# Will this change to a Trainium2 kernel pass its check?

The kernel runs 3 model parts in a row (lintf, moonenc, read2) on the 8 cores of one Trainium2 chip. It is written with Tile and Bass and kept as a source tree under src/, which a build step joins into one file. The check builds it, runs it in the instruction-level simulator with the race detector on, and compares the outputs with a reference. The source before the change passes.

## The change

~~~diff
--- a/src/lintf/merge.py
+++ b/src/lintf/merge.py
@@ -34,15 +34,14 @@
     act.wait_ge(K.vec, 3)
     vectors.out(act, c.cols[:, C.B_UP : C.B_UP + 4], up, 1, 4).then_inc(K.vec, 1)
     vectors.out(act, c.cols[: MC.KP, MC.GAIN : MC.GAIN + 16], gains, 4, MC.KB).then_inc(K.vec, 1)
-def sums(K, g):
+def sums(K, g, n):
     pe, L, M = K.pe, K.l, K.lm
     pe.wait_ge(M.land_mix[g], 16)
-    if g == 0:
-        for n in ("wo0", "wo1"):
-            pe.wait_ge(K.ring[N["l." + n] % RING], 16 * (N["l." + n] // RING + 1))
-    for n, out in enumerate(halves(K, g)):
-        at = slice(512 * n, 512 * n + 512)
-        mm.chain(pe, out, [(L.mixA[:, r, : ROWS[g]], L.wo[:, r, at]) for r in range(8)], start=False).then_inc(M.pe3, 1)
+    if g == n == 0:
+        for w in ("wo0", "wo1"):
+            pe.wait_ge(K.ring[N["l." + w] % RING], 16 * (N["l." + w] // RING + 1))
+    at = slice(512 * n, 512 * n + 512)
+    mm.chain(pe, halves(K, g)[n], [(L.mixA[:, r, : ROWS[g]], L.wo[:, r, at]) for r in range(8)], start=False).then_inc(M.pe3, 1)
 def moments(K, g, n):
     dve, pool, L, M, rows, dv0 = K.dve, K.pool, K.l, K.lm, ROWS[g], g * DV
     st, mv = L.st[:rows, g], L.mv[:rows, g]
@@ -75,17 +74,15 @@
     if g == 0:
         pe.wait_ge(M.dv1, DONE[1]["q"])
     x = L.xh2[:rows].rearrange("p (c j) -> p j c", j=8)
-    split = 5 if g == 0 else 8
-    for n, blocks in enumerate((range(split), range(split, 8))):
-        if blocks:
-            out = banks.half(K.pairs, n)
-            mm.turn(pe, K.c.ident, [(out[:, (j % split) * rows : (j % split + 1) * rows], x[:, j, :]) for j in blocks]).then_inc(M.pe3, 1)
+    for n, blocks in enumerate((range(5), range(5, 8))):
+        out = banks.half(K.pairs, n)
+        mm.turn(pe, K.c.ident, [(out[:, (j % 5) * rows : (j % 5 + 1) * rows], x[:, j, :]) for j in blocks]).then_inc(M.pe3, 1)
     for j in range(8):
-        at = (j % split) * rows + rows - 48
-        src = banks.half(K.pairs, j // split)[:, at : at + 48].rearrange("p (i r) -> p i r", r=16)
+        at = (j % 5) * rows + rows - 48
+        src = banks.half(K.pairs, j // 5)[:, at : at + 48].rearrange("p (i r) -> p i r", r=16)
         gain, bias = c[:, C.G_M[j] : C.G_M[j] + 1], c[:, C.B_M[j] : C.B_M[j] + 1]
         dst = L.h2[:, 3 * g : 3 * g + 3, j, :]
-        if j < split:
+        if j < 5:
             dve.wait_ge(M.pe3, g * PE + 3)
             dve.tensor_scalar(dst, src, gain, bias, OP.mult, OP.add).then_inc(M.dv3, 1)
         else:
@@ -97,8 +94,8 @@
         K.act.activation(K.l.x2[:, 512 * n : 512 * n + 512], src, AF.Copy).then_inc(K.lm.ac3, 1)
 def spread(K, g):
     pool, L, M = K.pool, K.l, K.lm
-    pool.wait_ge(M.dv3, (10, 23)[g])
-    pool.wait_ge(M.ac3, AC)
+    pool.wait_ge(M.dv3, (g + 1) * DV)
+    pool.wait_ge(M.ac3, (g + 1) * AC)
     for p in (2 * g, 2 * g + 1):
         i, n = C.PIECES[p]
         dst = L.h2A[:, 1024 * i : 1024 * (i + n)].rearrange("p (s f) -> p s f", s=8)
--- a/src/lintf/mlp.py
+++ b/src/lintf/mlp.py
@@ -31,7 +31,7 @@
     if i == 0:
         pe.wait_ge(K.ring[N["l.wd"] % RING], 16 * (N["l.wd"] // RING + 1))
     pe.wait_ge(M.hid, 4 * sum(first <= i for first, _ in C.PIECES))
-    for semaphore, count in (((M.ac2, 2 * mix.AC),), ((M.ac3, merge.AC),), ((M.pd, 1),), ((M.pa, 1),), ((M.pd, 2),), ((M.dv3, 23),))[i]:
+    for semaphore, count in (((M.ac2, 2 * mix.AC),), ((M.ac3, 2 * merge.AC),), ((M.pd, 1),), ((M.pa, 1),), ((M.pd, 2),), ((M.dv3, 2 * merge.DV),))[i]:
         pe.wait_ge(semaphore, count)
     acc = banks.bank(K.pairs, DOWN[i])[:, : C.NEXT]
     mm.chain(pe, acc, [(L.hid[:, m, i * P : (i + 1) * P], L.wd[:, m, : C.NEXT]) for m in range(4)]).then_inc(M.dn, 1)
@@ -51,7 +51,7 @@
 def bias(K):
     pe, M, c = K.pe, K.lm, K.c
     pe.wait_ge(K.ring[N["l.b_mdown"] % RING], 16 * (N["l.b_mdown"] // RING + 1))
-    pe.wait_ge(M.ac3, 7)
+    pe.wait_ge(M.ac3, 2 * merge.AC + 2)
     row = slice(C.ROW_D, C.ROW_D + 1)
     mm.chain(pe, banks.bank(K.pairs, 2)[:96, : C.NEXT], [(c.ones[row, :96], c.rows[row, : C.NEXT])], stop=False)
 def total(K, p):
@@ -65,7 +65,7 @@
         m.then_inc(M.sm, 1)
 def result(K):
     dve, L, M = K.dve, K.l, K.lm
-    dve.wait_ge(M.ac3, 7)
+    dve.wait_ge(M.ac3, 2 * merge.AC + 2)
     dve.wait_ge(M.sm, 1)
     dve.tensor_tensor(L.y[:, : C.NEXT], banks.bank(K.pairs, 2)[:96, : C.NEXT], L.x2[:, : C.NEXT], OP.add).then_inc(M.y, 1)
 
--- a/src/lintf/program.py
+++ b/src/lintf/program.py
@@ -42,49 +42,47 @@
     spin(3, 2)
     mix.turned(K, 0)
     merge.columns(K)
-    spin(6, 8)
+    merge.residual(K, 0)
+    spin(6, 4)
 def crossed(K, spin):
-    project.sums(K, 1, "k")
-    project.elu_act(K, 1, "k")
-    project.sums(K, 1, "q")
-    project.elu_dve(K, 1, "k")
-    project.elu_act(K, 1, "q")
-    merge.residual(K, 0)
-    merge.sums(K, 0)
+    for n in "kq":
+        project.sums(K, 1, n)
+        project.elu_act(K, 1, n)
+        project.elu_dve(K, 1, n)
+    project.sums(K, 1, "v")
+    project.v_out(K, 1)
+    merge.sums(K, 0, 0)
     merge.moments(K, 0, 0)
-    project.elu_dve(K, 1, "q")
     mix.turned_k(K, 1)
     mix.scores(K, 1)
+    for h in range(2):
+        mix.masked(K, 1, h)
+    merge.sums(K, 0, 1)
     merge.moments(K, 0, 1)
-    mix.masked(K, 1, 0)
-    project.sums(K, 1, "v")
+    mix.states(K, 1)
     merge.normed(K, 0)
-    project.v_out(K, 1)
-    mix.masked(K, 1, 1)
-    merge.turned(K, 0)
-    merge.spread(K, 0)
-    mix.states(K, 1)
     mix.outputs(K, 1)
     mix.divided(K, 1)
+    merge.turned(K, 0)
     mix.turned(K, 1)
+    merge.spread(K, 0)
     K.act.preload_act_table(AF.Gelu_apprx_tanh)
-    spin(1, 8)
+    merge.residual(K, 1)
+    spin(4, 9)
 def last(K):
-    mlp.up(K, 0)
-    mlp.up(K, 1)
-    merge.residual(K, 1)
-    merge.sums(K, 1)
     for n in range(2):
+        merge.sums(K, 1, n)
         merge.moments(K, 1, n)
-    merge.normed(K, 1)
-    mlp.up(K, 2)
-    mlp.down(K, 0)
+    for g in range(3):
+        mlp.up(K, g)
+        if g == 1:
+            merge.normed(K, 1)
     merge.turned(K, 1)
     merge.spread(K, 1)
     mlp.up(K, 3)
     merge.kept(K)
-    mlp.down(K, 1)
-    mlp.down(K, 2)
+    for i in range(3):
+        mlp.down(K, i)
     tables(K)
     moonenc.prepare(K)
     mlp.send(K, 0)
--- a/src/order.py
+++ b/src/order.py
@@ -2,9 +2,8 @@
 REST = (
     "l.x0", "l.x1", "l.x2", "l.g_a", "l.b_a", "l.g_m", "l.b_m", "l.b_k", "l.b_q", "l.wk", "l.wq", "l.wv", "l.b_v", "l.wo0", "l.wo1",
     "l.b_mup", "m.g_a0", "m.g_m0", "m.g_a1", "m.g_m1", "l.b_o", "l.b_mdown", "m.b_dn",
-    ("lm", "land_mix0", 16), ("lm", "out_mix0", 16), "l.wu", "l.wd",
-    ("lm", "land_mix1", 16), ("lm", "out_mix1", 16), "r.tab0", "m.wq0",
-    ("lm", "land_h3", 16), ("lm", "out_h", 64), "m.wk0", "m.wv0", "m.up0", "m.b_up0",
+    ("lm", "land_mix0", 16), ("lm", "out_mix0", 16), "l.wu", "l.wd", "m.up0", "m.b_up0",
+    ("lm", "land_mix1", 16), ("lm", "out_mix1", 16), "r.tab0", "m.wq0", "m.wk0", "m.wv0",
     ("lm", "land_p2", 16), ("lm", "out_p", 48), "m.wo0", "r.tab1",
     ("mm", "land_qkv0", 16), ("mm", "out_qkv0", 32), "m.dn0", "m.wq1", "m.wk1", "m.wv1",
     ("mm", "land_mix0", 16), ("mm", "out_mix0", 16), "r.tab2", ("mm", "peC", 3), "m.wo1", ("mm", "peC", 8), "m.up1", "m.b_up1",
~~~

## Review

Nothing has been printed yet beyond the change itself, which reworks src/lintf/merge.py, src/lintf/mlp.py, src/lintf/program.py and src/order.py. What do the present functions of src/lintf/merge.py wait for and increment, and which banks do they use?

~~~text
$ cat -n src/lintf/merge.py | sed -n '1,80p'
1	from src.common import banks, exchange, mm, norm, vectors
2	from src.common.names import AF, OP
3	from src.common.stream import RING
4	from src.lintf import config as C
5	from src.lintf import mix
6	from src.lintf.project import DONE
7	from src.moonenc import config as MC
8	from src.order import N
9	ROWS, SUMS = (48, 96), (4, 2)
10	PE, DV, AC = 4, 10, 4
11	def halves(K, g):
12	    return [banks.bank(K.pairs, SUMS[g] + n)[: ROWS[g], :] for n in range(2)]
13	def residual(K, g):
14	    pe, L, M, c, rows = K.pe, K.l, K.lm, K.c, ROWS[g]
15	    if g == 0:
16	        pe.wait_ge(M.ac2, mix.AC)
17	        pe.wait_ge(M.dv2, mix.DV)
18	        for n in ("xo", "b_o"):
19	            pe.wait_ge(K.ring[N["l." + n] % RING], 16 * (N["l." + n] // RING + 1))
20	    else:
21	        pe.wait_ge(M.dv2, mix.DV + 2)
22	    for n, out in enumerate(halves(K, g)):
23	        at = slice(512 * n, 512 * n + 512)
24	        pairs = [(c.ones[0:1, :rows], c.rows[C.ROW_O : C.ROW_O + 1, at]), (c.ident[:96, :rows], L.xo[:, at])]
25	        mm.chain(pe, out, pairs, stop=False)
26	def columns(K):
27	    pe, act, c = K.pe, K.act, K.c
28	    for n in ("l.b_mup", "m.g_a0", "m.g_m0", "m.g_a1", "m.g_m1"):
29	        pe.wait_ge(K.ring[N[n] % RING], 16 * (N[n] // RING + 1))
30	    pe.wait_ge(K.lm.dv2, 2)
31	    up, gains = banks.half(K.pairs, 2)[:, :8], banks.half(K.pairs, 3)[: MC.KP, :16]
32	    vectors.turn(pe, c, up, C.VEC_UP, 1, 512, 4)
33	    vectors.turn(pe, c, gains, MC.VEC, 4, MC.D, MC.KB).then_inc(K.vec, 1)
34	    act.wait_ge(K.vec, 3)
35	    vectors.out(act, c.cols[:, C.B_UP : C.B_UP + 4], up, 1, 4).then_inc(K.vec, 1)
36	    vectors.out(act, c.cols[: MC.KP, MC.GAIN : MC.GAIN + 16], gains, 4, MC.KB).then_inc(K.vec, 1)
37	def sums(K, g):
38	    pe, L, M = K.pe, K.l, K.lm
39	    pe.wait_ge(M.land_mix[g], 16)
40	    if g == 0:
41	        for n in ("wo0", "wo1"):
42	            pe.wait_ge(K.ring[N["l." + n] % RING], 16 * (N["l." + n] // RING + 1))
43	    for n, out in enumerate(halves(K, g)):
44	        at = slice(512 * n, 512 * n + 512)
45	        mm.chain(pe, out, [(L.mixA[:, r, : ROWS[g]], L.wo[:, r, at]) for r in range(8)], start=False).then_inc(M.pe3, 1)
46	def moments(K, g, n):
47	    dve, pool, L, M, rows, dv0 = K.dve, K.pool, K.l, K.lm, ROWS[g], g * DV
48	    st, mv = L.st[:rows, g], L.mv[:rows, g]
49	    dve.wait_ge(M.pe3, g * PE + 1 + n)
50	    last = norm.moments(dve, st[:, n : n + 1], halves(K, g)[n], 512)
51	    if n == 0:
52	        return
53	    last.then_inc(M.dv3, 1)
54	    dve.wait_ge(M.dv3, dv0 + 1)
55	    dve.bn_aggr(mv, st).then_inc(M.dv3, 1)
56	    dve.wait_ge(M.dv3, dv0 + 2)
57	    dve.tensor_scalar(mv[:, 1:2], mv[:, 1:2], C.EPS, None, OP.add).then_inc(M.dv3, 1)
58	    pool.wait_ge(M.dv3, dv0 + 3)
59	    norm.inverse(pool, L.rstd[:rows, g : g + 1], mv[:, 1:2], K.c.half[:rows]).then_inc(M.po3, 1)
60	def normed(K, g):
61	    dve, act, L, M, rows, dv0 = K.dve, K.act, K.l, K.lm, ROWS[g], g * DV
62	    half, mean, rstd, nmr = halves(K, g), L.mv[:rows, g, 0:1], L.rstd[:rows, g : g + 1], L.nmr[:rows, g : g + 1]
63	    dve.wait_ge(M.po3, g + 1)
64	    norm.minus(dve, nmr, mean, rstd).then_inc(M.dv3, 1)
65	    if g:
66	        for e in (dve, act):
67	            e.wait_ge(M.pe3, PE)
68	    norm.center(dve, L.xh2[:rows, :512], half[0], mean, rstd).then_inc(M.dv3, 1)
69	    act.wait_ge(M.dv3, dv0 + 4)
70	    norm.center_act(act, L.xh2[:rows, 512:], half[1], nmr, rstd).then_inc(M.ac3, 1)
71	def turned(K, g):
72	    pe, act, dve, L, M, c, rows = K.pe, K.act, K.dve, K.l, K.lm, K.c.cols, ROWS[g]
73	    pe.wait_ge(M.dv3, g * DV + 5)
74	    pe.wait_ge(M.ac3, g * AC + 1)
75	    if g == 0:
76	        pe.wait_ge(M.dv1, DONE[1]["q"])
77	    x = L.xh2[:rows].rearrange("p (c j) -> p j c", j=8)
78	    split = 5 if g == 0 else 8
79	    for n, blocks in enumerate((range(split), range(split, 8))):
80	        if blocks:
~~~

The lines showed that halves uses bank 4 and 5 for group 0 and bank 2 and 3 for group 1, and that turned waits on dv3 and ac3. How do the rest of turned, kept and spread count dv3 and ac3?

~~~text
$ cat -n src/lintf/merge.py | sed -n '71,125p'
71	def turned(K, g):
72	    pe, act, dve, L, M, c, rows = K.pe, K.act, K.dve, K.l, K.lm, K.c.cols, ROWS[g]
73	    pe.wait_ge(M.dv3, g * DV + 5)
74	    pe.wait_ge(M.ac3, g * AC + 1)
75	    if g == 0:
76	        pe.wait_ge(M.dv1, DONE[1]["q"])
77	    x = L.xh2[:rows].rearrange("p (c j) -> p j c", j=8)
78	    split = 5 if g == 0 else 8
79	    for n, blocks in enumerate((range(split), range(split, 8))):
80	        if blocks:
81	            out = banks.half(K.pairs, n)
82	            mm.turn(pe, K.c.ident, [(out[:, (j % split) * rows : (j % split + 1) * rows], x[:, j, :]) for j in blocks]).then_inc(M.pe3, 1)
83	    for j in range(8):
84	        at = (j % split) * rows + rows - 48
85	        src = banks.half(K.pairs, j // split)[:, at : at + 48].rearrange("p (i r) -> p i r", r=16)
86	        gain, bias = c[:, C.G_M[j] : C.G_M[j] + 1], c[:, C.B_M[j] : C.B_M[j] + 1]
87	        dst = L.h2[:, 3 * g : 3 * g + 3, j, :]
88	        if j < split:
89	            dve.wait_ge(M.pe3, g * PE + 3)
90	            dve.tensor_scalar(dst, src, gain, bias, OP.mult, OP.add).then_inc(M.dv3, 1)
91	        else:
92	            act.wait_ge(M.pe3, g * PE + 4)
93	            act.activation(dst, src, AF.Identity, scale=gain, bias=bias).then_inc(M.ac3, 1)
94	def kept(K):
95	    K.act.wait_ge(K.lm.dv3, DV + 5)
96	    for n, src in enumerate(halves(K, 1)):
97	        K.act.activation(K.l.x2[:, 512 * n : 512 * n + 512], src, AF.Copy).then_inc(K.lm.ac3, 1)
98	def spread(K, g):
99	    pool, L, M = K.pool, K.l, K.lm
100	    pool.wait_ge(M.dv3, (10, 23)[g])
101	    pool.wait_ge(M.ac3, AC)
102	    for p in (2 * g, 2 * g + 1):
103	        i, n = C.PIECES[p]
104	        dst = L.h2A[:, 1024 * i : 1024 * (i + n)].rearrange("p (s f) -> p s f", s=8)
105	        src = L.h2[:, i : i + n].rearrange("p i j r -> p (i j r)")
106	        exchange.gather(pool, dst, src, getattr(M, f"land_h{p}"), M.out_h, "R p f -> S p R f")
~~~

The call order of the phases is still unread apart from the lines of the change. In what order does src/lintf/program.py call the functions of project, mix, merge and mlp, and which spins lie between them?

~~~text
$ cat -n src/lintf/program.py | sed -n '1,80p'
1	from src.common import banks, exchange, warm
2	from src.common.names import AF
3	from src.lintf import merge, mix, mlp, norm1, project
4	from src.moonenc import program as moonenc
5	from src.moonenc.project import tables
6	from src.read2 import fill
7	from src.read2.config import WINDOWS
8	def start(K):
9	    K.c.make(K.pool, K.made)
10	    K.pool.memset(K.l.va[:], 1.0).then_inc(K.made, 1)
11	    K.pool.memset(K.l.state[:], 0.0).then_inc(K.made, 1)
12	    exchange.credit(K.pool, K.lm.ready, K.lm.out_ready)
13	    K.c.picker(K.nc, K.made)
14	    K.pe.wait_ge(K.made, 3)
15	def first(K, spin):
16	    norm1.rows(K)
17	    norm1.turns(K, 0)
18	    norm1.columns(K)
19	    spin(7, 3)
20	    norm1.turns(K, 1)
21	    norm1.turns(K, 2)
22	    spin(7, 2)
23	    norm1.out(K)
24	    project.sums(K, 0, "k", lambda: norm1.own_turns(K))
25	    norm1.own_out(K)
26	    norm1.own_spread(K)
27	    project.elu_act(K, 0, "k")
28	    project.sums(K, 0, "q")
29	    project.elu_dve(K, 0, "k")
30	    project.elu_act(K, 0, "q")
31	    mix.turned_k(K, 0)
32	    project.sums(K, 0, "v")
33	    project.elu_dve(K, 0, "q")
34	    project.v_out(K, 0)
35	    mix.scores(K, 0)
36	    for h in range(2):
37	        mix.masked(K, 0, h)
38	    mix.states(K, 0)
39	    mix.outputs(K, 0)
40	    mix.divided(K, 0)
41	    project.in_order(K)
42	    spin(3, 2)
43	    mix.turned(K, 0)
44	    merge.columns(K)
45	    spin(6, 8)
46	def crossed(K, spin):
47	    project.sums(K, 1, "k")
48	    project.elu_act(K, 1, "k")
49	    project.sums(K, 1, "q")
50	    project.elu_dve(K, 1, "k")
51	    project.elu_act(K, 1, "q")
52	    merge.residual(K, 0)
53	    merge.sums(K, 0)
54	    merge.moments(K, 0, 0)
55	    project.elu_dve(K, 1, "q")
56	    mix.turned_k(K, 1)
57	    mix.scores(K, 1)
58	    merge.moments(K, 0, 1)
59	    mix.masked(K, 1, 0)
60	    project.sums(K, 1, "v")
61	    merge.normed(K, 0)
62	    project.v_out(K, 1)
63	    mix.masked(K, 1, 1)
64	    merge.turned(K, 0)
65	    merge.spread(K, 0)
66	    mix.states(K, 1)
67	    mix.outputs(K, 1)
68	    mix.divided(K, 1)
69	    mix.turned(K, 1)
70	    K.act.preload_act_table(AF.Gelu_apprx_tanh)
71	    spin(1, 8)
72	def last(K):
73	    mlp.up(K, 0)
74	    mlp.up(K, 1)
75	    merge.residual(K, 1)
76	    merge.sums(K, 1)
77	    for n in range(2):
78	        merge.moments(K, 1, n)
79	    merge.normed(K, 1)
80	    mlp.up(K, 2)
~~~

The order of crossed and last up to line 80 is printed; residual(0) stood after elu_act(K, 1, "q") and now comes before the first project.sums of group 1. The merge waits on dv1 at DONE[1]["q"], which comes from project. How do sums, elu_act, elu_dve and v_out in src/lintf/project.py write the banks and count their semaphores?

~~~text
$ cat -n src/lintf/project.py | sed -n '1,80p'
1	from src.common import banks
2	from src.common.names import AF, OP, P
3	from src.common.stream import RING
4	from src.lintf import config as C
5	from src.lintf import norm1
6	from src.order import N
7	BANKS = ({"q": 4, "k": 5, "v": 6}, {"q": 0, "k": 1, "v": 6})
8	SUMS = ({"k": 6, "q": 7, "v": 8}, {"k": 9, "q": 10, "v": 11})
9	RELU = ({"k": 10, "q": 12}, {"k": 15, "q": 17})
10	DONE = ({"k": 26, "q": 27}, {"k": 29, "q": 30})
11	V = (14, 19)
12	BIAS = {"q": 0, "k": P, "v": 2 * P}
13	def loaded(K, engine, *names):
14	    for n in names:
15	        engine.wait_ge(K.ring[N["l." + n] % RING], 16 * (N["l." + n] // RING + 1))
16	def in_order(K):
17	    L, M = K.l, K.lm
18	    K.dve.wait_ge(M.land_x, 16)
19	    src = L.hB[:].rearrange("p s (b r) -> p b s r", r=16)
20	    K.dve.tensor_copy(L.hO[:].rearrange("p (b s r) -> p b s r", s=8, r=16), src).then_inc(M.dv1, 1)
21	def sums(K, g, s, meanwhile=None):
22	    pe, L, M = K.pe, K.l, K.lm
23	    acc = banks.bank(K.pairs, BANKS[g][s])[:, : C.HALF]
24	    row = slice(C.ROW_QK, C.ROW_QK + 1)
25	    ones = K.c.ones[row, :].unsqueeze(1).to_broadcast([1, 3, P])
26	    if g == 0:
27	        pe.wait_ge(K.vec, 2)
28	        loaded(K, pe, "w" + s, "b_" + s)
29	        if s == "v":
30	            pe.wait_ge(M.ac1, 9)
31	    else:
32	        pe.wait_ge(M.land_x, 16)
33	        if s == "v":
34	            pe.wait_ge(M.dv1, 28)
35	            pe.wait_ge(M.ac1, V[0])
36	    second = L.hB[:].rearrange("p s (j i r) -> p j i s r", j=8, i=3)
37	    w = {"q": L.wq, "k": L.wk, "v": L.wv}[s]
38	    acc3 = acc.rearrange("p (i t) -> p i t", i=3)
39	    bias = K.c.rows[row, BIAS[s] : BIAS[s] + P]
40	    if s != "v":
41	        pe.matmul(acc3, bias, ones, start=True, stop=False)
42	    else:
43	        pe.matmul(acc3, K.c.ones[row, :], bias.unsqueeze(1).to_broadcast([1, 3, P]), start=True, stop=False, skip_group_check=True)
44	    for n, j in enumerate(norm1.OUT):
45	        if n == 3 and meanwhile:
46	            meanwhile()
47	        if g == 0 and s == "k":
48	            pe.wait_ge(M.ac1 if j < 4 else M.dv1, 3 + j if j < 4 else norm1.out_done(j))
49	        stop = j == norm1.OUT[-1]
50	        if s != "v":
51	            rhs = L.hT[:, j, :] if g == 0 else second[:, j]
52	            out = acc if g == 0 else acc.rearrange("p (i s r) -> p i s r", i=3, s=8)
53	            last = pe.matmul(out, w[:, j, :], rhs, start=False, stop=stop)
54	        else:
55	            for i in range(3):
56	                at = i * P if g == 0 else (3 * j + i) * P
57	                tokens = (L.hT[:, j] if g == 0 else L.hO)[:, at : at + P]
58	                last = pe.matmul(acc[:, i * P : (i + 1) * P], tokens, w[:, j, :], start=False, stop=stop, skip_group_check=True)
59	    last.then_inc(M.pe1, 1)
60	def elu_act(K, g, s):
61	    act, L, M = K.act, K.l, K.lm
62	    e = L.e[:, "qk".index(s), :]
63	    act.wait_ge(M.pe1, SUMS[g][s])
64	    if g == 1:
65	        act.wait_ge(M.dv1, DONE[0][s])
66	    act.activation(e, banks.bank(K.pairs, BANKS[g][s])[:, : C.HALF], AF.Relu, scale=-1.0).then_inc(M.ac1, 1)
67	    act.wait_ge(M.ac1, RELU[g][s])
68	    act.activation(e, e, AF.Exp, scale=-1.0).then_inc(M.ac1, 1)
69	def elu_dve(K, g, s):
70	    dve, L, M = K.dve, K.l, K.lm
71	    out = (L.qT if s == "q" else L.kT)[:, g * C.HALF : (g + 1) * C.HALF]
72	    src = banks.bank(K.pairs, BANKS[g][s])[:, : C.HALF]
73	    dve.wait_ge(M.ac1, RELU[g][s] + 1)
74	    dve.scalar_tensor_tensor(out, src, 1.0, L.e[:, "qk".index(s), :], OP.add, OP.max).then_inc(M.dv1, 1)
75	def v_out(K, g):
76	    act, L, M = K.act, K.l, K.lm
77	    act.wait_ge(M.pe1, SUMS[g]["v"])
78	    act.wait_ge(K.made, 9)
79	    src = banks.bank(K.pairs, BANKS[g]["v"])[:, : C.HALF].rearrange("p (i h e) -> p i h e", i=3, h=2)
80	    act.activation(L.va[:, 3 * g : 3 * g + 3, :, 0:64], src, AF.Copy).then_inc(M.ac1, 1)
~~~

The waits of residual use dv2 and ac2 with mix.DV and mix.AC. What do the functions of src/lintf/mix.py wait for, increment and write?

~~~text
$ cat -n src/lintf/mix.py | sed -n '1,80p'
1	from src.common import banks, exchange, mm
2	from src.common.names import AF, OP, P
3	from src.lintf.project import DONE, V
4	PE, DV, AC = 6, 5, 4
5	TURNED_K = (range(3), range(3, 5))
6	SLOTS = (range(3), range(3, 5))
7	OUT, TURNED = (4, 6), (5, 7)
8	def turned_k(K, g):
9	    pe, act, L, M = K.pe, K.act, K.l, K.lm
10	    tiles = TURNED_K[g]
11	    out = banks.half(K.pairs, 7)
12	    pe.wait_ge(M.dv1, DONE[g]["k"])
13	    pe.wait_ge(*((M.ac2, AC) if g else (M.dv1, 25)))
14	    mm.turn(pe, K.c.ident, [(out[:, n * P : (n + 1) * P], L.kT[:, c * P : (c + 1) * P]) for n, c in enumerate(tiles)]).then_inc(M.pe2, 1)
15	    act.wait_ge(M.pe2, g * PE + 1)
16	    dst = L.ktok[:, tiles[0] : tiles[-1] + 1, :].rearrange("p c e -> p (c e)")
17	    act.activation(dst, out[:, : len(tiles) * P], AF.Copy).then_inc(M.ac2, 1)
18	def scores(K, g):
19	    pe, L, M = K.pe, K.l, K.lm
20	    pe.wait_ge(M.dv1, DONE[g]["q"])
21	    if g:
22	        pe.wait_ge(M.dv2, 2)
23	        pe.wait_ge(K.vec, 5)
24	    for i in range(3):
25	        tok = slice((3 * g + i) * P, (3 * g + i + 1) * P)
26	        for h in range(2):
27	            rows = slice(64 * h, 64 * h + 64)
28	            out = banks.bank(K.pairs, 2 + h)[:, i * P : (i + 1) * P]
29	            m = pe.matmul(out, L.kT[rows, tok], L.qT[rows, tok], start=True, stop=True, skip_group_check=True)
30	            if i == 2:
31	                m.then_inc(M.pe2, 1)
32	def masked(K, g, h):
33	    dve, L, M = K.dve, K.l, K.lm
34	    dve.wait_ge(M.pe2, g * PE + 2 + h)
35	    src = banks.bank(K.pairs, 2 + h)[:, : 3 * P].rearrange("p (i t) -> p i t", t=P)
36	    mask = K.c.mask[:].unsqueeze(1).to_broadcast([P, 3, P])
37	    dve.tensor_tensor(L.A[:, h, 3 * g : 3 * g + 3, :], src, mask, OP.mult).then_inc(M.dv2, 1)
38	def states(K, g):
39	    pe, act, L, M = K.pe, K.act, K.l, K.lm
40	    slots = SLOTS[g]
41	    act.wait_ge(K.made, 9)
42	    pe.wait_ge(M.ac2, g * AC + 1)
43	    pe.wait_ge(M.ac1, V[g])
44	    acc = banks.bank(K.pairs, 7)
45	    for s in slots:
46	        out = acc[:, (s - slots[0]) * 130 : (s - slots[0] + 1) * 130]
47	        last = mm.chain(pe, out, [(L.ktok[:, c, :], L.va[:, c].rearrange("p h e -> p (h e)")) for c in range(s + 1)])
48	    last.then_inc(M.pe2, 1)
49	    act.wait_ge(M.pe2, g * PE + 4)
50	    src = acc[:, : len(slots) * 130].rearrange("p (s e) -> p s e", e=130)
51	    for h in range(2):
52	        rows, cols = slice(64 * h, 64 * h + 64), slice(65 * h, 65 * h + 65)
53	        act.activation(L.state[rows, slots[0] : slots[-1] + 1, cols], src[rows, :, cols], AF.Copy).then_inc(M.ac2, 1)
54	def outputs(K, g):
55	    pe, L, M = K.pe, K.l, K.lm
56	    pe.wait_ge(M.dv2, g * DV + 2)
57	    pe.wait_ge(M.ac1, V[g])
58	    for i in range(3 * g, 3 * g + 3):
59	        tok = slice(i * P, (i + 1) * P)
60	        out = banks.bank(K.pairs, OUT[g])[:, (i % 3) * 130 : (i % 3 + 1) * 130]
61	        for h in range(2):
62	            last = mm.chain(pe, out[:, 65 * h : 65 * h + 65], [(L.A[:, h, i, :], L.va[:, i, h, :])], start=h == 0, stop=i == 0)
63	        if i in (1, 4):
64	            pe.wait_ge(M.ac2, g * AC + 3)
65	        if i:
66	            last = mm.chain(pe, out, [(L.qT[:, tok], L.state[:, i - 1, :])], start=False)
67	    last.then_inc(M.pe2, 1)
68	def divided(K, g):
69	    dve, L, M = K.dve, K.l, K.lm
70	    dve.wait_ge(M.pe2, g * PE + 5)
71	    tiles = slice(3 * g, 3 * g + 3)
72	    out = banks.bank(K.pairs, OUT[g])[:, :390].rearrange("p (i h e) -> p i h e", i=3, h=2)
73	    den = L.den[:, tiles, :]
74	    dve.tensor_scalar(den, out[:, :, :, 64], 1e-6, None, OP.add).then_inc(M.dv2, 1)
75	    dve.wait_ge(M.dv2, g * DV + 3)
76	    dve.reciprocal(den, den).then_inc(M.dv2, 1)
77	    dve.wait_ge(M.dv2, g * DV + 4)
78	    mix = L.mix[:, tiles, :].rearrange("p i (h e) -> p i h e", h=2)
79	    dve.tensor_tensor(mix, out[:, :, :, 0:64], den.unsqueeze(3).to_broadcast([P, 3, 2, 64]), OP.mult).then_inc(M.dv2, 1)
80	def turned(K, g):
~~~

The change alters the waits of down, bias and result in src/lintf/mlp.py. What do up, send, down, bias, total and result there wait for, increment and write?

~~~text
$ cat -n src/lintf/mlp.py | sed -n '1,80p'
1	from src.common import banks, exchange, mm
2	from src.common.names import AF, OP, P
3	from src.common.stream import RING
4	from src.lintf import config as C
5	from src.lintf import merge, mix
6	from src.order import N
7	DOWN = (7, 1, 7, 1, 7, 0)
8	def up(K, g):
9	    pe, act, L, M, c = K.pe, K.act, K.l, K.lm, K.c.cols
10	    i, n = C.PIECES[g // 2]
11	    if g == 0:
12	        pe.wait_ge(K.ring[N["l.wu"] % RING], 16 * (N["l.wu"] // RING + 1))
13	    pe.wait_ge(getattr(M, f"land_h{g // 2}"), 16)
14	    rows = L.h2A[:, 1024 * i : 1024 * (i + n)].rearrange("p (s i j r) -> p j i s r", s=8, i=n, j=8)
15	    if g >= 2:
16	        pe.wait_ge(M.dv2 if g == 2 else M.hid, 2 * mix.DV if g == 2 else 2 * (g - 3) + 2)
17	    acc = banks.bank(K.pairs, 4 + g % 3)
18	    for k in range(2):
19	        m = 2 * (g % 2) + k
20	        out = acc[:, k * n * P : (k + 1) * n * P].rearrange("p (i s r) -> p i s r", i=n, r=16)
21	        last = mm.chain(pe, out, [(L.wu[:, j, :].rearrange("p (c m) -> p m c", m=4)[:, m, :], rows[:, j]) for j in range(8)])
22	    last.then_inc(M.up, 1)
23	    act.wait_ge(K.vec, 5)
24	    act.wait_ge(M.up, g + 1)
25	    for k in range(2):
26	        m = 2 * (g % 2) + k
27	        src = acc[:, k * n * P : (k + 1) * n * P]
28	        act.activation(L.hid[:, m, i * P : (i + n) * P], src, AF.Gelu_apprx_tanh, bias=c[:, C.B_UP + m : C.B_UP + m + 1]).then_inc(M.hid, 1)
29	def down(K, i):
30	    pe, act, dve, L, M = K.pe, K.act, K.dve, K.l, K.lm
31	    if i == 0:
32	        pe.wait_ge(K.ring[N["l.wd"] % RING], 16 * (N["l.wd"] // RING + 1))
33	    pe.wait_ge(M.hid, 4 * sum(first <= i for first, _ in C.PIECES))
34	    for semaphore, count in (((M.ac2, 2 * mix.AC),), ((M.ac3, merge.AC),), ((M.pd, 1),), ((M.pa, 1),), ((M.pd, 2),), ((M.dv3, 23),))[i]:
35	        pe.wait_ge(semaphore, count)
36	    acc = banks.bank(K.pairs, DOWN[i])[:, : C.NEXT]
37	    mm.chain(pe, acc, [(L.hid[:, m, i * P : (i + 1) * P], L.wd[:, m, : C.NEXT]) for m in range(4)]).then_inc(M.dn, 1)
38	    if i % 2 == 0:
39	        dve.wait_ge(M.dn, i + 1)
40	        dve.tensor_copy(L.part[:, i, : C.NEXT], acc).then_inc(M.pd, 1)
41	    else:
42	        act.wait_ge(M.dn, i + 1)
43	        act.activation(L.part[:, i, : C.NEXT], acc, AF.Copy).then_inc(M.pa, 1)
44	def send(K, p):
45	    pool, L, M = K.pool, K.l, K.lm
46	    i, n = C.SENDS[p]
47	    pool.wait_ge(M.pd, (i + n + 1) // 2)
48	    pool.wait_ge(M.pa, (i + n) // 2)
49	    dst, src = L.got[:, i : i + n, : C.NEXT], L.part[:, i : i + n, : C.NEXT]
50	    exchange.scatter(pool, dst, src, getattr(M, f"land_p{p}"), M.out_p, "R (S r) i c -> S (R r) i c", r=16)
51	def bias(K):
52	    pe, M, c = K.pe, K.lm, K.c
53	    pe.wait_ge(K.ring[N["l.b_mdown"] % RING], 16 * (N["l.b_mdown"] // RING + 1))
54	    pe.wait_ge(M.ac3, 7)
55	    row = slice(C.ROW_D, C.ROW_D + 1)
56	    mm.chain(pe, banks.bank(K.pairs, 2)[:96, : C.NEXT], [(c.ones[row, :96], c.rows[row, : C.NEXT])], stop=False)
57	def total(K, p):
58	    pe, L, M = K.pe, K.l, K.lm
59	    i0, n = C.SENDS[p]
60	    pe.wait_ge(getattr(M, f"land_p{p}"), 16)
61	    last = p == len(C.SENDS) - 1
62	    pairs = [(K.c.pick[:, 80 - 16 * i : 176 - 16 * i], L.got[:, i, : C.NEXT]) for i in range(i0, i0 + n)]
63	    m = mm.chain(pe, banks.bank(K.pairs, 2)[:96, : C.NEXT], pairs, start=False, stop=last)
64	    if last:
65	        m.then_inc(M.sm, 1)
66	def result(K):
67	    dve, L, M = K.dve, K.l, K.lm
68	    dve.wait_ge(M.ac3, 7)
69	    dve.wait_ge(M.sm, 1)
70	    dve.tensor_tensor(L.y[:, : C.NEXT], banks.bank(K.pairs, 2)[:96, : C.NEXT], L.x2[:, : C.NEXT], OP.add).then_inc(M.y, 1)
~~~

The change moves m.up0, m.b_up0, m.wk0 and m.wv0 in REST and drops the land_h3 and out_h gate. How does src/order.py build N and the queue order from REST?

~~~text
$ cat -n src/order.py | sed -n '1,60p'
1	OWN = ("l.xo", "m.cos", "m.sin")
2	REST = (
3	    "l.x0", "l.x1", "l.x2", "l.g_a", "l.b_a", "l.g_m", "l.b_m", "l.b_k", "l.b_q", "l.wk", "l.wq", "l.wv", "l.b_v", "l.wo0", "l.wo1",
4	    "l.b_mup", "m.g_a0", "m.g_m0", "m.g_a1", "m.g_m1", "l.b_o", "l.b_mdown", "m.b_dn",
5	    ("lm", "land_mix0", 16), ("lm", "out_mix0", 16), "l.wu", "l.wd",
6	    ("lm", "land_mix1", 16), ("lm", "out_mix1", 16), "r.tab0", "m.wq0",
7	    ("lm", "land_h3", 16), ("lm", "out_h", 64), "m.wk0", "m.wv0", "m.up0", "m.b_up0",
8	    ("lm", "land_p2", 16), ("lm", "out_p", 48), "m.wo0", "r.tab1",
9	    ("mm", "land_qkv0", 16), ("mm", "out_qkv0", 32), "m.dn0", "m.wq1", "m.wk1", "m.wv1",
10	    ("mm", "land_mix0", 16), ("mm", "out_mix0", 16), "r.tab2", ("mm", "peC", 3), "m.wo1", ("mm", "peC", 8), "m.up1", "m.b_up1",
11	    ("mm", "land_qkv1", 16), ("mm", "out_qkv1", 32), "m.dn1", "r.g_m", "r.g_out", "r.tab3",
12	    ("mm", "land_mix1", 16), ("mm", "out_mix1", 16), "r.tab4", "r.gate", "r.up", "r.tab5", "r.wd",
13	)
14	_NAMES = [x for x in REST if isinstance(x, str)]
15	N = {name: n for n, name in enumerate(_NAMES[:12] + list(OWN) + _NAMES[12:])}
~~~

The lines of src/order.py showed N numbering names with OWN put after the twelfth, so moving m.up0 and m.b_up0 renumbers the six loads between l.wd and m.wo0, but not how gates hold the queue. What remains of src/lintf/mix.py from turned on, above all the banks it writes and the waits there?

~~~text
$ cat -n src/lintf/mix.py | sed -n '80,115p'
80	def turned(K, g):
81	    pe, act, pool, L, M = K.pe, K.act, K.pool, K.l, K.lm
82	    pe.wait_ge(M.dv2, g * DV + 5)
83	    if g:
84	        pe.wait_ge(M.ac2, AC + 3)
85	    out = banks.half(K.pairs, TURNED[g])
86	    mm.turn(pe, K.c.ident, [(out[:, n * P : (n + 1) * P], L.mix[:, 3 * g + n, :]) for n in range(3)]).then_inc(M.pe2, 1)
87	    act.wait_ge(M.pe2, g * PE + 6)
88	    dst = L.mixT[:, g].rearrange("p s i r -> p i s r")
89	    act.activation(dst, out[:, : 3 * P].rearrange("p (i s r) -> p i s r", i=3, r=16), AF.Copy).then_inc(M.ac2, 1)
90	    pool.wait_ge(M.ac2, g * AC + 4)
91	    src = L.mixT[:, g].rearrange("p s i r -> p s (i r)")
92	    exchange.scatter(pool, L.mixA[:, :, 48 * g : 48 * g + 48], src, M.land_mix[g], M.out_mix[g], "R p S f -> S p R f")
~~~

The queue order and gates of REST were printed, yet not their issue. How does src/common/stream.py issue the loads, reuse the ring semaphores and hold the gates?

~~~text
$ cat -n src/common/stream.py | sed -n '1,80p'
1	RING = 16
2	def ring(tc):
3	    return [tc.alloc_semaphore(f"load{k}") for k in range(RING)]
4	def run(queue, K, names, numbers, loads):
5	    for name in names:
6	        if not isinstance(name, str):
7	            marks, semaphore, count = name
8	            queue.wait_ge(getattr(getattr(K, marks), semaphore), count)
9	            continue
10	        n = numbers[name]
11	        if n >= RING:
12	            queue.wait_ge(K.ring[n % RING], 16 * (n // RING))
13	        queue.dma_start(*loads[name]).then_inc(K.ring[n % RING], 16)
~~~

The tiles of the lintf layer and of the loads were named but not placed. Which lines of src/ place tiles at fixed offsets or hold the addresses of the tiles loaded by m.up0, m.wk0 and m.wv0?

~~~text
$ grep -rnE 'up0|b_up|\"wk|\"wv|offset|alias|wk\b.*=|\.up\b|wu\b|h2A|place\(' src
src/schedule.py:23:    K.pairs, K.ring, K.c = banks.place(nc), stream.ring(tc), Consts(nc)
src/schedule.py:50:    both = [K.c.ident, K.r.h2A, K.r.rmsA, K.r.tab, K.r.tabT, K.r.tab4, *K.pairs]
src/common/arena.py:24:        return self.nc.alloc_sbuf_tensor_at(f"{self.layer}_{name}", list(shape), dtype, offset=self.start + at)
src/common/banks.py:2:def place(nc):
src/order.py:5:    ("lm", "land_mix0", 16), ("lm", "out_mix0", 16), "l.wu", "l.wd",
src/order.py:7:    ("lm", "land_h3", 16), ("lm", "out_h", 64), "m.wk0", "m.wv0", "m.up0", "m.b_up0",
src/order.py:10:    ("mm", "land_mix0", 16), ("mm", "out_mix0", 16), "r.tab2", ("mm", "peC", 3), "m.wo1", ("mm", "peC", 8), "m.up1", "m.b_up1",
src/order.py:12:    ("mm", "land_mix1", 16), ("mm", "out_mix1", 16), "r.tab4", "r.gate", "r.up", "r.tab5", "r.wd",
src/moonenc/mlp.py:40:    wait_load(K, f"b_up{l}")
src/moonenc/mlp.py:50:                w = M.up[:k, b, :].rearrange("p (c m) -> p m c", m=C.HB)[:, m + n, :]
src/moonenc/plan.py:8:        self.up = z.put("up", [KP + 1, KB, HID], BF)
src/moonenc/loads.py:18:        out[f"m.up{l}"] = M.up[: C.KP], ins["w_up"][l].rearrange(by_dim, b=4)
src/moonenc/loads.py:19:        out[f"m.b_up{l}"] = M.up[C.KP : C.KP + 1, 3, :], ins["b_up"][l : l + 1, :]
src/read2/readout.py:8:    x = R.h2A
src/read2/mlp.py:104:    exchange.gather(pool, R.h2A[:], R.h2[:], T.land_h2, T.sent, "R r c -> S (R r) c")
src/read2/plan.py:13:        self.h2A = z.put("h2A", [P, D], BF)
src/read2/loads.py:8:        "r.up": (R.gu[:, :, C.HID :], ins["w_up"].rearrange(by_dim, b=C.KB)),
src/build.py:20:    return SRC.parent / (module.replace(".", "/") + ".py")
src/build.py:47:        self.prefix = "" if name == "src.main" else name.removeprefix("src.").replace(".", "_") + "__"
src/build.py:89:            self.edits.append((n.lineno, n.col_offset, n.end_col_offset, new))
src/build.py:95:                self.edit(n.lineno, n.col_offset, n.id, new)
src/build.py:103:                        self.edits.append((a.lineno, a.col_offset, a.end_col_offset, f"{a.name} as {self.prefix}{short}"))
src/build.py:105:                        self.edits.append((a.lineno, a.col_offset, a.end_col_offset, f"{a.name}, {short} as {self.prefix}{short}"))
src/build.py:108:            self.edits.append((n.lineno, n.col_offset, n.end_col_offset, "global " + ", ".join(self.prefix + x for x in n.names)))
src/build.py:112:            self.edit(n.lineno, line.index(n.name.encode(), line.index(b"class " if isinstance(n, ast.ClassDef) else b"def ", n.col_offset) + 4), n.name, self.prefix + n.name)
src/build.py:181:    def place(name):
src/build.py:186:                place(x)
src/build.py:191:            place(name)
src/build.py:195:        where.append((len(out), name.replace(".", "/") + ".py"))
src/lintf/mlp.py:12:        pe.wait_ge(K.ring[N["l.wu"] % RING], 16 * (N["l.wu"] // RING + 1))
src/lintf/mlp.py:14:    rows = L.h2A[:, 1024 * i : 1024 * (i + n)].rearrange("p (s i j r) -> p j i s r", s=8, i=n, j=8)
src/lintf/mlp.py:21:        last = mm.chain(pe, out, [(L.wu[:, j, :].rearrange("p (c m) -> p m c", m=4)[:, m, :], rows[:, j]) for j in range(8)])
src/lintf/mlp.py:22:    last.then_inc(M.up, 1)
src/lintf/mlp.py:24:    act.wait_ge(M.up, g + 1)
src/lintf/merge.py:104:        dst = L.h2A[:, 1024 * i : 1024 * (i + n)].rearrange("p (s f) -> p s f", s=8)
src/lintf/plan.py:18:        self.wq, self.wk, self.wv = (z.put(n, [P, 8, P], BF) for n in ("wq", "wk", "wv"))
src/lintf/plan.py:22:        self.wu = z.put("wu", [P, 8, 512], BF)
src/lintf/plan.py:23:        self.h2A = zone("x").put("h2A", [P, 6144], BF)
src/lintf/loads.py:27:        "l.wu": (L.wu[:], ins["w_mup"].rearrange(by_dim, j=8)),
src/lintf/program.py:73:    mlp.up(K, 0)
(44 lines in all)
~~~

The lines showed stream.run making its queue wait, before each load numbered 16 or more, for the load 16 numbers earlier, arena.py line 24 placing tiles at fixed offsets and turned using halves 5 and 7. Where does src/lintf/plan.py place each tile?

~~~text
$ cat -n src/lintf/plan.py | sed -n '1,75p'
1	from src.common.arena import Zone
2	from src.common.names import BF, F32, P
3	class Plan:
4	    def __init__(self, nc):
5	        def zone(name):
6	            return Zone(nc, name, "l")
7	        z = zone("x")
8	        self.x = z.put("x", [P, 3, 1024], BF)
9	        self.hO = z.put("hO", [P, 3072], BF)
10	        self.xh = zone("hid").put("xh", [P, 3, 1024], BF)
11	        z = zone("norm")
12	        self.hT = z.put("hT", [P, 8, 384], BF)
13	        self.hB = z.put("hB", [P, 8, 384], BF)
14	        z = zone("read")
15	        self.xhO = z.put("xhO", [96, 1024], BF)
16	        self.hN = z.put("hN", [P, 8, 48], BF)
17	        z = zone("qkv")
18	        self.wq, self.wk, self.wv = (z.put(n, [P, 8, P], BF) for n in ("wq", "wk", "wv"))
19	        self.wo = zone("wo").put("wo", [P, 8, 1024], BF)
20	        z = zone("mlp")
21	        self.wd = z.put("wd", [P, 4, 1024], BF)
22	        self.wu = z.put("wu", [P, 8, 512], BF)
23	        self.h2A = zone("x").put("h2A", [P, 6144], BF)
24	        self.got = zone("norm").put("got", [P, 6, 1024], BF)
25	        self.hid = zone("hid").put("hid", [P, 4, 768], BF)
26	        self.part = zone("wo").put("part", [P, 6, 1024], BF)
27	        z = zone("keep")
28	        self.qT = z.put("qT", [P, 768], BF)
29	        self.kT = z.put("kT", [P, 768], BF)
30	        self.e = z.put("e", [P, 2, 384], F32)
31	        self.xh2 = z.put("xh2", [96, 1024], BF, at=3072)
32	        z.at = 6144
33	        self.ktok = z.put("ktok", [P, 5, P], BF)
34	        self.va = z.put("va", [P, 6, 2, 65], BF)
35	        self.A = z.put("A", [P, 2, 6, P], BF)
36	        self.state = z.put("state", [P, 5, 130], BF)
37	        self.mix = z.put("mix", [P, 6, P], BF)
38	        self.mixT = z.put("mixT", [P, 2, 8, 3, 16], BF)
39	        self.mixA = z.put("mixA", [P, 8, 96], BF)
40	        self.xo = z.put("xo", [96, 1024], BF)
41	        self.h2 = z.put("h2", [P, 6, 8, 16], BF)
42	        z.at = 21696
43	        self.x2 = z.put("x2", [96, 1024], F32)
44	        self.y = z.put("y", [96, 1024], BF)
45	        self.st = z.put("st", [P, 2, 2, 6], F32)
46	        self.mv = z.put("mv", [P, 6, 2], F32)
47	        self.rstd = z.put("rstd", [P, 6], F32)
48	        self.nmr = z.put("nmr", [P, 3], F32)
49	        self.den = z.put("den", [P, 6, 2], F32)
50	NAMES = ("out_x", "pe1", "ac1", "dv1", "po1", "pe2", "ac2", "dv2", "pe3", "ac3", "dv3", "po3", "up", "hid", "dn", "pd", "pa", "sm", "bp", "bd", "ba", "bs", "y", "ready", "out_ready", "out_mix0", "out_mix1", "out_h", "out_p", "out_b")
51	LANDS = ("x", "mix0", "mix1", "h0", "h1", "h2", "h3", "p0", "p1", "p2", "b0", "b1")
52	class Marks:
53	    def __init__(self, tc):
54	        for n in NAMES:
55	            setattr(self, n, tc.alloc_semaphore("l_" + n, fresh=n == "ready"))
56	        for n in LANDS:
57	            setattr(self, "land_" + n, tc.alloc_semaphore("l_land_" + n, fresh=True))
58	        self.land_mix, self.out_mix = [self.land_mix0, self.land_mix1], [self.out_mix0, self.out_mix1]
~~~

moonenc/plan.py line 8 was shown to put the tile up in a zone z with KP + 1 partitions. In which zone does src/moonenc/plan.py place up, wk, wv and the others?

~~~text
$ cat -n src/moonenc/plan.py | sed -n '1,75p'
1	from src.common.arena import Zone
2	from src.common.names import BF, F32, P
3	from src.moonenc.config import D, HB, HID, KB, KP, OWN
4	class Plan:
5	    def __init__(self, nc, y):
6	        z = Zone(nc, "turnw", "m")
7	        self.w = {n: z.put("w" + n, [KP, KB, D], BF) for n in "qkvo"}
8	        self.up = z.put("up", [KP + 1, KB, HID], BF)
9	        self.dn = z.put("dn", [P, HB, D], BF)
10	        z = Zone(nc, "wo", "m")
11	        self.qkvA = z.put("qkvA", [P, 6, 156], BF, at=12288)
12	        self.mixA = z.put("mixA", [OWN, 8, 52], BF)
13	        z = Zone(nc, "keep", "m", span=21696)
14	        self.x0 = y[:, :D]
15	        self.x = z.put("x", [OWN, D], F32)
16	        self.xh = z.put("xh", [OWN, D], BF)
17	        self.hT = z.put("hT", [KP, KB, OWN], BF)
18	        self.hM = z.put("hM", [KP + 1, KB, OWN], BF)
19	        self.qkv = z.put("qkv", [OWN, 8, 3, 52], BF)
20	        self.qT = z.put("qT", [P, 768], BF)
21	        self.kT = z.put("kT", [P, 768], BF)
22	        self.tmp = z.put("tmp", [OWN, 4, 2, 8, 16], F32)
23	        z.at -= 4096
24	        self.pr = z.put("pr", [P, 2, 768], BF)
25	        self.pT = z.put("pT", [P, 2, 6, P], BF)
26	        self.mix = z.put("mix", [P, 6, 52], BF)
27	        self.mT = z.put("mT", [KP, KB, OWN], BF)
28	        self.hid = z.put("hid", [P, HB, OWN], BF)
29	        self.y = z.put("y", [OWN, D], BF)
30	        self.st = z.put("st", [OWN, 1, 6], F32)
31	        self.mv = z.put("mv", [OWN, 2], F32)
32	        self.rstd = z.put("rstd", [OWN, 1], F32)
33	        self.rq = z.put("rq", [OWN, 1], F32)
34	        self.turn = z.put("turn", [OWN, 2, 2, 16], F32)
35	        self.nm = z.put("nm", [P, 6], F32)
36	        self.rs = z.put("rs", [P, 6], F32)
37	NAMES = ("peA", "acA", "dvA", "poA", "peB", "acB", "dvB", "sc", "mx", "ex", "tn", "evd", "eva", "va", "peC", "acC", "dvC", "poC", "vec")
38	class Marks:
39	    def __init__(self, tc):
40	        for n in NAMES:
41	            setattr(self, n, tc.alloc_semaphore("m_" + n))
42	        self.land_qkv = [tc.alloc_semaphore(f"m_land_qkv{l}", fresh=True) for l in range(2)]
43	        self.land_qkv0, self.land_qkv1 = self.land_qkv
44	        self.land_v = [tc.alloc_semaphore(f"m_land_v{l}", fresh=True) for l in range(2)]
45	        self.land_mix = [tc.alloc_semaphore(f"m_land_mix{l}", fresh=True) for l in range(2)]
46	        self.land_mix0, self.land_mix1 = self.land_mix
47	        self.out_qkv0, self.out_qkv1, self.out_mix0, self.out_mix1 = (tc.alloc_semaphore(f"m_out{n}") for n in range(4))
~~~

The moved m.up0 load now lands earlier in turnw. Does the changed kernel pass?

## Verdict

1. The change moves residual, project.sums "v", turned and spread, splits group 1's turned over banks 0 and 1, and sends m.up0, m.wk0, m.wv0 without the land_h3 and out_h gate.
2. Counts: a group gives dv3 3+2+5=10, ac3 1+3=4, pe3 2+2=4. So 20, 8 and, with kept's two, 10 are exact.
3. Banks 4 and 5: residual(0) waits dv2 5 and ac2 4, after divided(0) and mix.turned(0) have read them. The spin in bank 4 follows turned(0), which waits dv3 5.
4. Bank 1 weighs most: turned(1) now writes it and down(1) overwrites it. down(1) waits ac3 8, past the three ACT reads; down(5) waits dv3 20 for bank 0. turned(1) itself waits dv3 15 and ac3 5, past turned(0)'s reads.
5. Banks 2 and 3: residual(1) waits dv2 7, both masked reads; bias waits ac3 10, after kept.
6. xh2 lies over e: both elu_dve stand on DVE before moments(0, 1), whose dv3 1 and 2 DVE itself waits for before normed(0) writes xh2; ACT waits dv3 4.
7. Order: on Pool the mix scatter now precedes spread(0). It needs ac2 8, which no h piece feeds, so no cycle was found.
8. Loads: ring numbers come from N, and each load numbered 16 or more waits for the load 16 numbers earlier. The moved loads go to turnw, which lintf/plan.py does not use.
9. Open: the simulator's accumulation-group rules were not read; likely harmless.

Forecast: passes.

## The check

~~~text
tile_stack_lintf_moonenc_read2.py: 41 modules, 1841 lines
Relative error of output 0 in the simulator: 3.094e-03
Relative error of output 1 in the simulator: 3.563e-03
Relative error of output 2 in the simulator: 9.174e-03
1 passed
~~~

## What the pass rests on

The check passed, so none of the hazards fired. For bank 1, mlp.down(1) also waits for hid 8, and ACT issues those Gelu writes of up(3) after turned(1), which covers its ac3 wait. In spread, dv3 20 counts DVE writes only. Does spread(1) fail with the old ac3 count of 4?

The wait in spread for ac3 at (g + 1) * AC guards the reading of L.h2[:, 3:6] by the gather of spread(1). In the changed turned(1), ACT writes blocks 5, 6 and 7 and takes ac3 to 8, while before DVE wrote all eight blocks. With AC, the count 4 is already reached in group 0, and dv3 20 covers only the five DVE blocks. DVE waits for pe3 7, ACT for pe3 8, so nothing printed orders ACT's three writes before the gather on Pool. The race detector should report RaceCondition on h2, unless the gather reads unwritten bytes first.

~~~diff
--- a/src/lintf/merge.py
+++ b/src/lintf/merge.py
@@ -95,7 +95,7 @@
 def spread(K, g):
     pool, L, M = K.pool, K.l, K.lm
     pool.wait_ge(M.dv3, (g + 1) * DV)
-    pool.wait_ge(M.ac3, (g + 1) * AC)
+    pool.wait_ge(M.ac3, AC)
     for p in (2 * g, 2 * g + 1):
         i, n = C.PIECES[p]
         dst = L.h2A[:, 1024 * i : 1024 * (i + n)].rearrange("p (s f) -> p s f", s=8)
~~~

The build should succeed and the run should fail with a data race: RaceCondition between an ACT activation writing l_h2 in turned(1) and the Pool gather of spread(1) reading it; an uninitialized read of l_h2 is the less likely form.

~~~text
tile_stack_lintf_moonenc_read2.py: 41 modules, 1841 lines
E   concourse.bass_interp.WorkerRaceCondition: Worker process crashed during simulation: 1 (exit code 1), 2 (exit code 1), 3 (exit code 1), 4 (exit code 1), 5 (exit code 1), 6 (exit code 1), 7 (exit code 1), 8 (exit code 1)
E   Worker 1 raised bass_rust.RaceCondition: Single-core race (core 0)
E   READ(timed_kernel/l_h2_133) without proper synchronization with prior op WRITE(timed_kernel/l_h2_133) which is Activation instruction #45, but this READ is only synchronized with Activation instructions through #42.
E   Prior Instruction I-982 : ACT Activation wait:S[l_pe3]>=8 out=[dt.bfloat16@timed_kernel/l_h2_133_set+464:[[768, 128], [128, 3], [1, 16]]] in=[dt.bfloat16@pair0_set+1072:[[2048, 128], [1, 48]], dt.float32@timed_kernel/c_cols_100_set+23:[[64, 128], [1, 1]], dt.float32@timed_kernel/c_cols_100_set+22:[[64, 128], [1, 1]], 0] func=ActivationFunctionType.Identity  update:S[l_ac3]++1 layer=timed_kernel
E   Current Instruction I-989 :  PL RemoteDMABroadcastHostgenTriggerAnt wait:S[l_ac3]>=4 out=[dt.bfloat16@timed_kernel/l_h2A_117_set+3072:[[6144, 128], [1, 2048]]] in=[dt.bfloat16@timed_kernel/l_h2_133_set+384:[[768, 128], [1, 256]]] contiguous_bytes=512 remote_sem=158 remote_sem_name=l_land_h2 local_sem_update=SyncUpdate(sync_type='semaphore', id=150, ant_name='l_out_h', update_mode='sem-add-imm', update_value=16, update_reg=None) src_stride_d=0 src_stride_i=262144 src_stride_j=0 dst_stride_s=512 dst_stride_i=262144 dst_stride_j=0 dim_i=128 dim_j=1 dst_shared=False cce=0 cce_dtype=0 replica_group_size=8 port_peer_only=False  layer=timed_kernel
E   Prior WRITE AP: PhysicalAccessPattern(ap=[[768, 128], [128, 3], [1, 16]], offset=464, dtype=dt.bfloat16, dynamic_ap_info=None, memref='timed_kernel/l_h2_133', memsetref='timed_kernel/l_h2_133_set', shape_register=None, bass_ap=None)
E   Current READ AP: PhysicalAccessPattern(ap=[[768, 128], [1, 256]], offset=384, dtype=dt.bfloat16, dynamic_ap_info=None, memref='timed_kernel/l_h2_133', memsetref='timed_kernel/l_h2_133_set', shape_register=None, bass_ap=None)
E   Shadow view of prior WRITE:730
E   Shadow view of current READ:742
E   Prior Instruction Traceback:
E     File "test_sim_stack_lintf_moonenc_read2.py", line 1161, in test_tile_stack_lintf_moonenc_read2
E       _rtest()
E     File "test_sim_stack_lintf_moonenc_read2.py", line 867, in test_tile_stack_lintf_moonenc_read2
E       _ret = tile_stack_lintf_moonenc_read2_kernel(tc, ins, outs)
E     File "src/main.py:12, in tile_stack_lintf_moonenc_read2_kernel
E       schedule__run(tc, ins, outs)
E     File "src/schedule.py:62, in schedule__run
E       lintf_program__run(K)
E     File "src/lintf/program.py:103, in lintf_program__run
E       lintf_program__last(K)
E     File "src/lintf/program.py:80, in lintf_program__last
E       lintf_merge__turned(K, 1)
E     File "src/lintf/merge.py:90, in lintf_merge__turned
E       act.activation(dst, src, common_names__AF.Identity, scale=gain, bias=bias).then_inc(M.ac3, 1)
E   Current Instruction Traceback:
E     File "test_sim_stack_lintf_moonenc_read2.py", line 1161, in test_tile_stack_lintf_moonenc_read2
E       _rtest()
E     File "test_sim_stack_lintf_moonenc_read2.py", line 867, in test_tile_stack_lintf_moonenc_read2
E       _ret = tile_stack_lintf_moonenc_read2_kernel(tc, ins, outs)
E     File "src/main.py:12, in tile_stack_lintf_moonenc_read2_kernel
E       schedule__run(tc, ins, outs)
E     File "src/schedule.py:62, in schedule__run
E       lintf_program__run(K)
E     File "src/lintf/program.py:103, in lintf_program__run
E       lintf_program__last(K)
E     File "src/lintf/program.py:81, in lintf_program__last
E       lintf_merge__spread(K, 1)
E     File "src/lintf/merge.py:103, in lintf_merge__spread
E       common_exchange__gather(pool, dst, src, getattr(M, f"land_h{p}"), M.out_h, "R p f -> S p R f")
E     File "src/common/exchange.py:4, in common_exchange__gather
...
E     File "concourse/bass.py", line 830, in remote_dma_broadcast_einops
E   caused by RuntimeError: in instruction I-989: OpDebugInfo(OpDebugInfoData { op_name: None, tensorizer_id: None, filename: Some("tile_stack_lintf_moonenc_read2.py"), lineno: Some(296), bass_funcname: Some("common_exchange__gather"), kernel_name: Some("test_tile_stack_lintf_moonenc_read2:timed_kernel"), 
E   (The other workers' errors are in this exception's `raised`, and on stderr.)
1 failed
~~~

## Why

In src/lintf/merge.py the changed turned(1) has ACT write blocks 5 to 7 of L.h2[:, 3:6], counted on ac3, while DVE writes the other five, counted on dv3. The changed spread(1) waits on Pool for dv3 at 20 and ac3 at 8, which covers both engines' writes before the gather reads h2; this version passed. With ac3 put back to 4, the run failed with RaceCondition: the gather's read of l_h2 was synchronized through Activation instruction #42, but the prior write was #45. The runs isolate that wait only, not the moved phases, the banks or the reordered loads. Before the change, DVE wrote all eight blocks, covered by dv3 at 23. In these versions spread(1) held where its counts reached the last h2 write of each writing engine, and failed where ac3 stopped short of ACT's.

Read before the verdict: src/lintf/merge.py:1-80, src/lintf/merge.py:71-125, src/lintf/program.py:1-80, src/lintf/project.py:1-80, src/lintf/mix.py:1-80, src/lintf/mlp.py:1-80, src/order.py:1-60, src/lintf/mix.py:80-115, src/common/stream.py:1-80, src/lintf/plan.py:1-75, src/moonenc/plan.py:1-75.
